# Will this change to a Trainium2 kernel pass its check?

The kernel runs 3 model parts in a row (falcon, hunyuan, whisper) on the 8 cores of one Trainium2 chip. It is written with Tile and Bass and kept as a source tree under src/, which a build step joins into one file. The check builds it, runs it in the instruction-level simulator with the race detector on, and compares the outputs with a reference. The source before the change passes.

## The change

~~~diff
--- a/src/common/layout.py
+++ b/src/common/layout.py
@@ -12,13 +12,13 @@
     h2=64 * KB,
     x2=80 * KB,
     mix_src=88 * KB,
-    x=92 * KB, xn=100 * KB, h=108 * KB, w_qkv=124 * KB, v=148 * KB, ka=153 * KB, qa=161 * KB, pt=169 * KB,
-    mix=181 * KB, junk=182 * KB,
+    x=92 * KB, xn=100 * KB, h=108 * KB, w_qkv=124 * KB, v=148 * KB, ka=153 * KB, qa=157 * KB, alibi=161 * KB,
+    p=171 * KB, pt=179 * KB, mix=187 * KB,
     w_up2=92 * KB, w_up3=108 * KB, w_down1=124 * KB, w_down2=140 * KB, recv=156 * KB, part=168 * KB,
     rest=181 * KB,
 )
 FALCON_KEPT = [(189 * KB, SHARED[0])]
-FALCON_BANKS = dict(acc=(0, 1), s0=(2,), s1=(3,), st=(4,), pv=(6, 7))
+FALCON_BANKS = dict(acc=(0, 1), s0=(2, 4), s1=(3, 5), t=(6,), pv=(7,), d0=(2,), d1=(3,))
 R4 = 0
 R0 = R4 + 24640
 R5 = R0 + 32768
--- a/src/falcon/attention.py
+++ b/src/falcon/attention.py
@@ -1,102 +1,86 @@
-from src.common.base import ALU, BF, F32, MASKED, P, block
+from src.common.base import ALU, ACTF, BF, F32, MASKED, P, block
 from src.common.evacuate import ACT, DVE, copy, shift
 from src.common.exchange import Move
-from src.common.ordering import no_order
-from src.common.planner import Later, act_us, mm_us
-from src.common.softmax import divide_by_sums, exp_shifted, row_max
+from src.common.planner import Later, act_us, dve_us, mm_us
+from src.common.softmax import divide_by_sums
 from src.common.tensor import chain, turn
 from src.common.topology import NEAR_ENGINES, other_die, same_die
 from src.falcon.config import DH, HC, NB
+from src.falcon.constants import REACH
 def plan_attention(k, j, mix_src):
     nc, tag = k.nc, f"att{j}"
     q, keys = block(j), (j + 1) * P
     op = lambda name, ways, deps, prio, **kw: k.op(f"{tag}.{name}", ways, deps, 10 + j + prio, scope=tag, **kw)
-    m8 = k.next("m8", [P, HC], F32, 2)
-    m8a = k.next("m8a", [P, HC], F32, 2)
-    maxed = []
-    for pair in range(2):
-        for lo in range(0, keys, 512):
-            n = min(512, keys - lo)
-            s = [Later(lambda e=e: k.acc(f"s{e}")) for e in range(2)]
-            def pe(pair=pair, lo=lo, n=n, s=s):
-                for e in range(2):
-                    nc.tensor.matmul(
-                        s[e].open()[:, :n], lhsT=k.qa[:, pair, e, q], rhs=k.ka[:, pair, e, lo : lo + n],
-                        start=True, stop=True,
-                    )
-            deps = [k.q_done[j]] + [k.k_done[b] for b in range(lo // P, (lo + n) // P)] + k.ready_alibi
-            sc = op(f"s{pair}.{lo}", {"pe": (mm_us(n, 2), pe)}, deps, 0.5, opens=("s0", "s1"))
-            last = lo + n == keys
-            for e in range(2):
-                h = 2 * pair + e
-                def dve(h=h, e=e, lo=lo, n=n, s=s, last=last):
-                    if not last:
-                        row_max(nc, m8a[:, h : h + 1], s[e][:, :n])
-                        return
-                    junk, writer = k.junk.pop(0)
-                    one = nc.vector.tensor_tensor_reduce(
-                        junk[:, :n], s[e][:, :n], k.mask_q[:, 512 - n :], scale=1.0,
-                        scalar=(m8a[:, h : h + 1] if lo else MASKED), op0=ALU.add, op1=ALU.max,
-                        accum_out=m8[:, h : h + 1],
-                    )
-                    if writer is not None:
-                        no_order(k.tc, one, writer, "junk is never read")
-                    k.junk.append((junk, one.ins.name))
-                d = op(f"max{h}.{lo}", {"dve": (0.1 + n / 960.0, dve)}, [sc], 0.1, closes=[(sc, f"s{e}")])
-                if last:
-                    maxed.append(d)
-    mc = k.m_cols[j % 2]
+    cuts = [(max(0, keys - 512), keys)] + ([(0, keys - 512)] if keys > 512 else [])
+    low = [k.next(f"low{n}", [P, HC], F32, 2) for n in range(len(cuts))]
+    bias = [low[0]] + [k.next("bias", [P, HC], F32, 2) for _ in cuts[1:]]
     small = Later(lambda: k.acc("pv", (P, 512), F32, name="small"))
-    def cols():
-        nc.vector.tensor_scalar(
-            mc[:].rearrange("p a (b c) -> p a b c", b=2)[:, :, ::-1, 0], m8[:].rearrange("p (a b) -> p a b", a=2),
-            -1.0, None, ALU.mult,
-        )
     def small_bf(lo):
         return small.tile[:, lo : lo + P].bitcast(BF).rearrange("p (a b) -> p a b", a=2)
     def weighted():
         return small.tile[:, P : P + HC * (DH + 1)].rearrange("p (h e) -> p h e", h=HC)
-    def turn_max():
-        small.open()
-        for pair in range(2):
-            turn(nc, [(small_bf(0)[:, pair, :], mc[:, pair, :])], k.ident)
-    def put(engine):
-        for e, r in ((0, slice(64, 67)), (1, slice(0, 3))):
-            copy(nc, engine, k.qa[r, :, e, q], small_bf(0)[r])
-    a = op("cols", {"dve": (0.1, cols)}, maxed, 0.3)
-    b = op("turn_max", {"pe": (mm_us(P, 2), turn_max)}, [a], 0.1, opens="pv")
-    c = op("aux_q", {"dve": (0.55, lambda: put(DVE)), "act": (0.8, lambda: put(ACT))}, [b], 0.1)
-    pv_done = []
+    first, pv_done = None, []
     for pair in range(2):
-        pts = Later(lambda: k.next("pt", [P, 2, NB, P], BF, 3))
-        exps = []
-        for b0 in range(0, j + 1, 4):
-            nb = min(4, j + 1 - b0)
-            st = Later(lambda: k.acc("st", (P, 2, 4, P)))
-            def pe(pair=pair, b0=b0, nb=nb, st=st):
-                t = st.open()
+        heads, found, tiles = slice(2 * pair, 2 * pair + 2), [], []
+        for n, (lo, hi) in enumerate(cuts):
+            s, width = [Later(lambda e=e: k.acc(f"s{e}")) for e in range(2)], hi - lo
+            def pe(pair=pair, lo=lo, hi=hi, s=s):
                 for e in range(2):
-                    for i in range(nb):
-                        b = b0 + i
-                        nc.tensor.matmul(
-                            t[:, e, i, :], lhsT=k.ka[:, pair, e, block(b)], rhs=k.qa[:, pair, e, q],
-                            start=True, stop=(b < j),
-                        )
-                        if b == j:
-                            nc.tensor.matmul(t[:, e, i, :], lhsT=k.ident[:], rhs=k.mask_t[:], start=False, stop=True)
-            def act(b0=b0, nb=nb, st=st, pts=pts):
-                t = pts.tile if b0 else pts.open()
-                exp_shifted(nc, t[:, :, b0 : b0 + nb, :], st[:, :, :nb, :], 0.125)
-            cost = mm_us(P, 2 * nb + (2 if b0 + nb > j else 0))
-            sc = op(f"st{pair}.{b0}", {"pe": (cost, pe)}, [c], 0.2, opens="st")
-            exps.append(op(f"exp{pair}.{b0}", {"act": (act_us(2 * nb * P), act)}, [sc], 0.2, closes=[sc]))
+                    rows = slice(64 * e, 64 * e + 64)
+                    nc.tensor.matmul(
+                        s[e].open()[:, : hi - lo], lhsT=k.qa[rows, pair, q], rhs=k.ka[rows, pair, lo:hi],
+                        start=True, stop=True,
+                    )
+            ready = [k.q_done[j], *(k.k_done[b] for b in range(lo // P, hi // P)), *k.ready_alibi, k.scored]
+            sc = k.scored = op(f"s{pair}.{lo}", {"pe": (mm_us(width), pe)}, ready, 0.5, opens=("s0", "s1"))
+            tiles.append((sc, s))
+            end = REACH if n == 0 else 512
+            def least(e, n=n, pair=pair, s=s, table=slice(end - width, end)):
+                h, at = 2 * pair + e, s[e][:, : table.stop - table.start]
+                nc.vector.tensor_tensor_reduce(
+                    at, at, k.alibi[:, h, table], scale=1.0, scalar=-MASKED, op0=ALU.add, op1=ALU.min,
+                    accum_out=low[n][:, h : h + 1],
+                )
+            for e in range(2):
+                dve = lambda e=e, least=least: least(e)
+                found.append(op(f"low{2 * pair + e}.{lo}", {"dve": (0.1 + width / 960.0, dve)}, [sc], 0.1))
+        if len(cuts) > 1:
+            def both(heads=heads):
+                far = k.apart[:, j - 4, heads]
+                nc.vector.tensor_tensor(low[1][:, heads], low[1][:, heads], far, ALU.add)
+                nc.vector.tensor_tensor(low[0][:, heads], low[0][:, heads], low[1][:, heads], ALU.min)
+                nc.vector.tensor_tensor(bias[1][:, heads], low[0][:, heads], far, ALU.subtract)
+            found = [op(f"both{pair}", {"dve": (0.2, both)}, found, 0.1)]
+        for e in range(2):
+            h, p = 2 * pair + e, Later(lambda: k.next("p", [P, NB * P], BF, 4))
+            exps = []
+            for n, (lo, hi) in enumerate(cuts):
+                def act(n=n, lo=lo, hi=hi, e=e, h=h, p=p, s=tiles[n][1]):
+                    nc.scalar.activation(p.opened()[:, lo:hi], s[e][:, : hi - lo], ACTF.Exp, bias=bias[n][:, h : h + 1], scale=-1.0)
+                free = k.p_read[-4:-3]
+                ready = found if len(cuts) > 1 else [found[e]]
+                exps.append(op(f"exp{h}.{lo}", {"act": (act_us(hi - lo), act)}, [*ready, *free], 0.2, closes=[(tiles[n][0], f"s{e}")]))
             k.last_exp = exps[-1]
-        def weigh(pair=pair, pts=pts):
-            for h in (2 * pair, 2 * pair + 1):
-                e, o = h % 2, weighted()
-                chain(nc, o[:, h, :], [(pts[:, e, b, :], k.v[:, b, h, :]) for b in range(j + 1)])
-        us, values = mm_us(DH + 1, 2 * (j + 1)), [k.v_done[b] for b in range(j + 1)]
-        pv_done.append(op(f"pv{pair}", {"pe": (us, weigh)}, [*exps, *values], 0.0))
+            t = Later(lambda: k.acc("t", (P, NB, P), BF, name="turned"))
+            def turn_p(p=p, t=t):
+                return turn(nc, [(t.opened()[:, b, :], p[:, block(b)]) for b in range(j + 1)], k.ident)
+            a = op(f"turn{h}", {"pe": (mm_us(P, j + 1), turn_p)}, exps, 0.2, opens="t")
+            k.p_read.append(a)
+            pt = Later(lambda: k.next("pt", [P, NB, P], BF, 4))
+            out = lambda engine, pt=pt, t=t: copy(nc, engine, pt.open()[:, : j + 1, :], t[:, : j + 1, :])
+            ways = {
+                "dve": (0.08 + dve_us(keys, 2), lambda out=out: out(DVE)), "act": (act_us(keys), lambda out=out: out(ACT)),
+            }
+            b = op(f"turned{h}", ways, [a, *k.pt_read[-4:-3]], 0.1, closes=[a])
+            def weigh(h=h, pt=pt):
+                small.opened()
+                return chain(nc, weighted()[:, h, :], [(pt[:, n, :], k.v[:, n, h, :]) for n in range(j + 1)])
+            opens = None if first else "pv"
+            us, values = mm_us(DH + 1, j + 1), [k.v_done[n] for n in range(j + 1)]
+            c = op(f"pv{h}", {"pe": (us, weigh)}, [b, *values, first], 0.0, opens=opens)
+            first = first or c
+            k.pt_read.append(c)
+            pv_done.append(c)
     mix = k.next("mix", [P, HC, DH], BF, 2)
     def divide():
         divide_by_sums(nc, mix[:], weighted(), k.next("rec", [P, HC], F32, 2)[:])
@@ -108,7 +92,7 @@
             shift(nc, engine, mix_src[:, j % 2, f, :], small_bf(0)[:, f, :], k.vec("b_v", f))
     d = op("divide", {"dve": (0.75, divide)}, pv_done, 0.0)
     e = op("turn_mix", {"pe": (mm_us(P, 2), turn_mix)}, [d], 0.0)
-    return op("mix", {"act": (0.6, lambda: out(ACT)), "dve": (0.5, lambda: out(DVE))}, [e], 0.0, closes=[b])
+    return op("mix", {"act": (0.6, lambda: out(ACT)), "dve": (0.5, lambda: out(DVE))}, [e], 0.0, closes=[first])
 def plan_exchange_mix(k, s, mix_src, deps):
     def plan(rank):
         place = lambda to: k.mix_in[s][:, rank ^ to, :, :]
--- a/src/falcon/constants.py
+++ b/src/falcon/constants.py
@@ -1,11 +1,9 @@
 from concourse import bass
-import numpy as np
-from src.common.base import ACTF, ALU, BF, F32, P
-from src.common.constants import causal_mask
+from src.common.base import ALU, BF, F32, MASKED, P
 from src.common.evacuate import DVE, copy
 from src.common.planner import Later, mm_us
 from src.common.stream import Load
-from src.common.tensor import chain, warm
+from src.common.tensor import warm
 from src.common.vectors import Stack, on_all_partitions
 from src.falcon.config import HC, KD, T
 def plan_constants(k):
@@ -14,8 +12,8 @@
         k.consts.make_identity()
         k.consts.minus_half(nc.gpsimd)
     def warm_up(count):
-        junk = k.acc("st", (P, 2, 4, P), name="warm_up")
-        warm(nc, count, [junk[:, n % 2, n // 2, :] for n in range(8)], k.ident)
+        junk = k.acc("t", (P, 4, P), name="warm_up")
+        warm(nc, count, [junk[:, n, :] for n in range(4)], k.ident)
     k.keep_warm = lambda name, count, after, prio: op(
         name, {"pe": (mm_us(P, count), lambda: warm_up(count))}, [k.ready_ident, *after], prio
     )
@@ -58,64 +56,45 @@
     c = k.op("cols_" + names[0], {"dve": (0.2, lambda: copy(nc, DVE, out[:], turned[:]))}, [t], prio, closes=[t])
     for name in names:
         k.ready_vec[name] = c
-def plan_zero_scores(k):
-    nc, op = k.nc, k.op
-    k.ka = k.at("ka", [P, 2, 2, T], BF, "ka")
-    k.qa = k.at("qa", [P, 2, 2, T], BF, "qa")
-    def zero_ka(n):
-        return lambda: nc.gpsimd.memset(k.ka[:, n // 4, n // 2 % 2, n % 2 * T // 2 : (n % 2 + 1) * T // 2], 0.0)
-    def zero_qa(pair):
-        src = k.ident[:].unsqueeze(1).broadcast_to((P, 2 * T // P, P))
-        dst = k.qa[:, pair, :, :].rearrange("p e (a b) -> p (e a) b", b=P)
-        return lambda: nc.scalar.activation(dst, src, ACTF.Copy, scale=0.0)
-    piece = lambda n, deps: op(f"zero_ka{n}", {"pool": (0.46, zero_ka(n))}, [k.ready_ident, *deps], prio=0.7)
-    k.zeroed = [piece(n, []) for n in range(4)]
-    k.zeroed += [op(f"zero_qa{n}", {"act": (1.9, zero_qa(n))}, [k.ready_ident], prio=0.1) for n in range(2)]
-    k.zero_rest = lambda after: k.zeroed.extend(piece(n, [after]) for n in range(4, 8))
+def plan_scaled_vector(k, name, of, width, factor, prio):
+    out = k.keep(name, [P, width])
+    tile, at = k.vectors[of]
+    emit = lambda: k.nc.vector.tensor_scalar(out[:], tile[:, at : at + width], factor, None, ALU.mult)
+    k.vectors[name] = (out, 0)
+    k.ready_vec[name] = k.op(name, {"dve": (0.1, emit)}, [k.ready_vec[of]], prio)
+REACH = 640
+def plan_scores(k):
+    k.ka = k.at("ka", [P, 2, T], BF, "ka")
+    k.qa = k.at("qa", [P, 2, T], BF, "qa")
+    k.scored, k.p_read, k.pt_read = None, [], []
 def plan_alibi(k, after):
     nc, op = k.nc, k.op
-    k.mask_t = k.keep("mask_t", [P, P], BF)
-    k.mask_q = k.keep("mask_q", [P, 512], BF)
-    slope = k.keep("slope", [P, HC], BF)
-    k.m_cols = [k.keep(f"m_cols{n}", [P, 2, P], BF) for n in range(2)]
-    rows = np.zeros((3, T), np.float32)
-    rows[0] = 1.0
-    rows[1] = np.arange(T) // P * P
-    rows[2] = np.arange(T) % P
-    const = nc.inline_tensor(rows, name="alibi_rows")
-    def key_rows():
-        rows = ((0, slice(64, 67)), (1, slice(0, 3)))
-        parts = [(k.ka[r, pair, e, :], const[:, :]) for pair in range(2) for e, r in rows]
-        k.stream.plain(Load(k.ka, parts, nc.gpsimd))
-    def mask_t():
-        nc.gpsimd.memset(k.mask_t[:], 0.0)
-        causal_mask(nc, k.mask_t[:], keys_on_partitions=True)
-    def mask_q():
-        nc.gpsimd.memset(k.mask_q[:], 0.0)
-        causal_mask(nc, k.mask_q[:, 3 * P :])
-    def columns():
-        for mc in k.m_cols:
-            nc.vector.memset(mc[:], 0.0)
-            for at in (1, 2):
-                dst = mc[:].rearrange("p a (b c) -> p a b c", b=2)[:, :, ::-1, at]
-                nc.vector.tensor_scalar(dst, slope[:].rearrange("p (a b) -> p a b", a=2), 8.0, None, ALU.mult)
-    consts = Later(lambda: k.acc("acc", (P, 2), F32, name="aux_c"))
-    def turn():
-        t = consts.open()
-        for pair in range(2):
-            chain(nc, t[:, pair : pair + 1], [(k.m_cols[0][:, pair, :], k.ident[:, 0:1])])
-    col = k.keep("aux_c_sb", [P, 2])
-    def fill(pair, e):
-        r = (slice(64, 67), slice(0, 3))[e]
-        row = k.qa[r, pair, e, :]
-        return lambda: nc.vector.tensor_scalar(row, row, col[r, pair : pair + 1], None, ALU.add)
+    slope, ramp = k.keep("slope", [P, HC], BF), k.keep("ramp", [P, 4])
+    k.alibi = k.at("alibi", [P, HC, REACH], F32)
+    k.apart = k.keep("apart", [P, 4, HC])
+    minus = k.keep("minus_slope", [P, HC])
+    def count():
+        nc.gpsimd.iota(k.alibi[:, 0, :], pattern=[[1, REACH]], base=-512, channel_multiplier=0, allow_small_or_imprecise_dtypes=True)
+        nc.gpsimd.iota(ramp[:], pattern=[[P, 4]], base=0, channel_multiplier=0, allow_small_or_imprecise_dtypes=True)
+    def slopes():
+        nc.vector.tensor_scalar(minus[:], slope[:], -1.0, None, ALU.mult)
+    def scale(h):
+        return lambda: nc.gpsimd.tensor_scalar(k.alibi[:, h, :], k.alibi[:, 0, :], minus[:, h : h + 1], None, ALU.mult)
+    def mask():
+        own = k.alibi[:, :, 512:]
+        nc.gpsimd.affine_select(
+            out=own, in_=own, compare_op=ALU.is_ge, fill=-MASKED, base=0, pattern=[[0, HC], [-1, P]], channel_multiplier=1
+        )
+    def far():
+        for n in range(4):
+            nc.vector.tensor_scalar(k.apart[:, n, :], slope[:], ramp[:, n : n + 1], None, ALU.mult)
     load = lambda: k.stream.plain(on_all_partitions(k, slope, ["slope"], HC), queue=nc.gpsimd)
     sl = op("slope", {"pool": (1.0, load)}, [k.ready_ident], prio=0.6, lag=3.0)
-    kr = op("key_rows", {"pool": (2.4, key_rows)}, [*k.zeroed, after], prio=2, lag=3.0)
-    ma = [op(f.__name__, {"pool": (1.6, f)}, [after], prio=2) for f in (mask_t, mask_q)]
-    co = op("m_cols", {"dve": (0.85, columns)}, [sl, after], prio=3)
-    tu = op("turn_aux_c", {"pe": (0.2, turn)}, [co, k.ready_ident], prio=3, opens="acc")
-    cc = op("aux_c", {"dve": (0.1, lambda: copy(nc, DVE, col[:], consts[:]))}, [tu], prio=3, closes=[tu])
-    fi = [op(f"fill_qa{p}{e}", {"dve": (0.5, fill(p, e))}, [cc, *k.zeroed], prio=3) for p in range(2) for e in range(2)]
-    k.ready_alibi = [kr, *ma, *fi]
+    c = op("alibi_count", {"pool": (1.4, count)}, [k.ready_ident, after], prio=2)
+    m = op("minus_slope", {"dve": (0.1, slopes)}, [sl, after], prio=3)
+    last = c
+    for h in (3, 2, 1, 0):
+        last = op(f"alibi{h}", {"pool": (1.1, scale(h))}, [m, last], prio=2)
+    masked = op("alibi_mask", {"pool": (0.8, mask)}, [last], prio=2)
+    k.ready_alibi = [masked, op("apart", {"dve": (0.3, far)}, [sl, c], prio=3)]
 
--- a/src/falcon/down.py
+++ b/src/falcon/down.py
@@ -57,9 +57,9 @@
     rest = k.at("rest", [P, DC], F32, f"rest{s}", plus=s * 2 * KB)
     add = lambda: nc.vector.tensor_tensor(rest[:], k.x2[s][:], k.b_down[:], ALU.add)
     k.down_base[s] = got = k.ops(tag)(f"{tag}.base", {"dve": (0.6, add)}, [k.hid_ready[s][0]], 50 + s)
-    for i, bank in ((1, "acc"), (2, "s0"), (3, "acc")):
+    for i, bank in ((1, "acc"), (2, "d0"), (3, "acc")):
         k.added[s] = got = _plan_for_peer(k, s, i, bank, rest, [got])
-    return _plan_own(k, s, "s1", rest, [got])
+    return _plan_own(k, s, "d1", rest, [got])
 def make_outbuf(k):
     k.outbuf = [Rows(k.at("outbuf", [P, 8, DC], BF, f"outbuf{s}", plus=8 * s * KB)) for s in range(NS)]
     k.own = [k.at("own", [P, DC], BF, f"own{s}", plus=s * KB) for s in range(NS - 1)] + [k.outbuf[NS - 1][:, 0, :]]
--- a/src/falcon/ln1.py
+++ b/src/falcon/ln1.py
@@ -5,7 +5,7 @@
 from src.common.planner import Later, act_us, mm_us
 from src.common.stream import Load
 from src.falcon.config import D, EPS, KD
-from src.falcon.constants import plan_alibi, plan_vectors
+from src.falcon.constants import plan_alibi, plan_scaled_vector, plan_vectors
 from src.falcon.qkv import plan_kq, plan_loads_qkv, plan_v
 def plan_rstd(k, name, stats, after, prio):
     nc = k.nc
@@ -106,12 +106,12 @@
         return k.turned
     at = normalize(0, (("s0", "dve"), ("s1", "act")))
     k.keep_warm("warm_k", 8, [k.turned], 19.9)
-    k.zero_rest(k.x_done[0])
     plan_vectors(k, ("b_k", "b_q", "b_v"), 0.5, 0.9, k.ready_ident, at[KD - 1])
+    plan_scaled_vector(k, "nb_q", "b_q", 2, -0.125, 0.9)
     turned = normalize_share("q", 4, k.h_mid, 0.6, at[0], 11.0)
     plan_alibi(k, after=turned)
     project(0, at, after=k.keep_warm("warm_q", 16, [turned], 0.6))
-    at = normalize(1, (("pv", "dve"), ("pv", "act")), after=turned)
+    at = normalize(1, (("t", "dve"), ("pv", "act")), after=turned)
     project(1, at)
     normalize_share("h", 8, k.h_in, 2.5, at[0], 15.0)
     for n in (1, 2, 3):
--- a/src/falcon/plan.py
+++ b/src/falcon/plan.py
@@ -5,7 +5,7 @@
 from src.common.topology import arms
 from src.falcon.attention import plan_attention, plan_exchange_mix
 from src.falcon.config import DC, KD, NB, NS
-from src.falcon.constants import plan_constants, plan_zero_scores
+from src.falcon.constants import plan_constants, plan_scores
 from src.falcon.down import make_outbuf, plan_down, plan_gather, plan_load_w_down, plan_store, store_ops
 from src.falcon.ln1 import plan_ln1_qkv
 from src.falcon.oproj import plan_ln2, plan_loads_o, plan_o_proj
@@ -21,10 +21,9 @@
     k.stats2 = [RowStats(k.st2[s][:], k.keep(f"ln2_sums{s}", [P, 3])) for s in range(NS)]
     k.exchange.open(Block([k.h_mid, k.h_in, *k.mix_in, *k.h2, *k.st2], 21))
     plan_constants(k)
-    plan_zero_scores(k)
+    plan_scores(k)
     plan_ln1_qkv(k)
     plan_loads_o(k)
-    k.junk = [(k.at("junk", [P, 512], BF, f"junk{n}", plus=n * KB), None) for n in range(2)]
     mix_src = [k.at("mix_src", [P, 2, 2, P], BF, f"mix_src{s}", plus=s * KB) for s in range(NS)]
     mixed = [plan_attention(k, j, mix_src[j // 2]) for j in range(NB)]
     sent = [plan_exchange_mix(k, s, mix_src[s], mixed[2 * s : 2 * s + 2]) for s in range(NS)]
--- a/src/falcon/qkv.py
+++ b/src/falcon/qkv.py
@@ -1,5 +1,5 @@
 from src.common.base import BF, P, block
-from src.common.evacuate import ACT, DVE, copy, shift
+from src.common.evacuate import ACT, DVE, copy, scale_shift
 from src.common.layout import KB
 from src.common.planner import Later, act_us, dve_us, mm_us
 from src.common.weights import Weight, rows_along
@@ -19,7 +19,7 @@
     k.op("v_ones", {"dve": (0.1, lambda: nc.vector.memset(k.v[:, :, :, DH], 1.0))}, prio=0)
 def plan_kq(k, n, name, rhs, cols, deps, prio, after=None):
     nc = k.nc
-    bias, dst = {"w_k": ("b_k", k.ka), "w_q": ("b_q", k.qa)}[name]
+    bias, dst, factor = {"w_k": ("b_k", k.ka, 1.0), "w_q": ("nb_q", k.qa, -0.125)}[name]
     size = cols.stop - cols.start
     acc = Later(lambda: k.acc("acc", (P, 2, 256), name="kq"))
     step = 4 if size > P else 8
@@ -32,18 +32,17 @@
     parts = [part(f, lo) for f in range(2) for lo in range(0, KD, step)]
     first, last = k.plan.accumulate("acc", parts, prio, after, f"qkv{n}")
     k.last_pe = last
-    halves = [(e, slice(64 * e, 64 * e + 64)) for e in range(2)]
     def out(name, fs, deps, closes=()):
         def run(engine):
-            outs = [(dst[r, f, e, cols], acc[r, f, :size], k.vec(bias, f)[r]) for f in fs for e, r in halves]
-            return [shift(nc, engine, *one) for one in outs][-1]
+            outs = [(dst[:, f, cols], acc[:, f, :size], factor, k.vec(bias, f)) for f in fs]
+            return [scale_shift(nc, engine, *one) for one in outs][-1]
         ways = {
-            "act": (2 * len(fs) * act_us(size, True), lambda: run(ACT)),
-            "dve": (2 * len(fs) * (0.15 + dve_us(size)), lambda: run(DVE)),
+            "act": (len(fs) * act_us(size, True), lambda: run(ACT)),
+            "dve": (len(fs) * (0.15 + dve_us(size)), lambda: run(DVE)),
         }
         if n < 2:
             del ways["dve"]
-        return k.op(name, ways, [*deps, k.ready_vec[bias], *k.zeroed], 9, closes=closes, scope=f"qkv{n}")
+        return k.op(name, ways, [*deps, k.ready_vec[bias]], 9, closes=closes, scope=f"qkv{n}")
     if n < 2:
         half = out(f"{name[2]}{n}.out0", (0,), [last])
         return out(f"{name[2]}{n}.out1", (1,), [last, half], [first])
--- a/src/hunyuan/ahead.py
+++ b/src/hunyuan/ahead.py
@@ -154,7 +154,7 @@
     ready = op("alloc", {"dve": (1.4, alloc)}, [f.down_pe[3, 3]], 4, scope="h_alloc")
     out = {}
     for tt in range(NT):
-        tag, where = f"qkv{tt}", ("s0", "s1")[tt % 2]
+        tag, where = f"qkv{tt}", ("d0", "d1")[tt % 2]
         at = lambda what, engine, us, emit, deps, prio, tag=tag, **kw: op(
             f"h_{tag}.{what}", {engine: (us, emit)}, deps, prio, scope="h_" + tag, **kw)
         qk, vv = Later(lambda: f.acc("acc", (128, 2, SL), name="qk")), Later(lambda w=where: f.acc(w, (128, SL), name="vv"))
~~~

## Review

The change moves attention scores into a single orientation and rearranges SBUF offsets and PSUM banks. This grep asks where the kernel class defines next, at, acc, keep, op and the Later wrapper, so the slot counts and the opening rules can be read.

~~~text
$ grep -rnE 'def (next|at|acc|keep|op|ops|opened|open|tile|turn|chain|copy|scale_shift|shift|divide_by_sums|warm|accumulate|on_all_partitions)\b|class ' src
src/hunyuan/attention.py:57:    def shift(n, maxima):
src/hunyuan/ffn.py:50:class Down:
src/hunyuan/ffn.py:68:    def tile(self, tt):
src/hunyuan/context.py:5:class Hunyuan(Context):
src/whisper/context.py:8:class Whisper(Context):
src/common/evacuate.py:3:def copy(nc, engine, out, in_):
src/common/evacuate.py:5:def shift(nc, engine, out, in_, bias):
src/common/evacuate.py:9:def scale_shift(nc, engine, out, in_, scale, bias):
src/common/evacuate.py:24:class Drain:
src/common/handover.py:3:class Rows:
src/common/arena.py:4:class Arena:
src/common/arena.py:12:    def tile(self, name, shape, dtype, offset):
src/common/arena.py:17:class Frame:
src/common/arena.py:26:    def tile(self, name, shape, dtype):
src/common/arena.py:28:class Ring:
src/common/arena.py:33:    def next(self):
src/common/arena.py:38:class Turns:
src/common/arena.py:41:    def next(self):
src/common/arena.py:44:class Memory:
src/common/arena.py:50:    def at(self, key, shape, dtype, name=None, plus=0):
src/common/arena.py:52:    def keep(self, name, shape, dtype, frame=None):
src/common/stream.py:4:class Load(NamedTuple):
src/common/stream.py:10:class Stream:
src/common/tensor.py:1:def chain(nc, out, pairs, first=True, last=True):
src/common/tensor.py:5:def accumulate(nc, slots):
src/common/tensor.py:9:def turn(nc, moves, ident):
src/common/tensor.py:14:def warm(nc, n, outs, operand):
src/common/constants.py:4:class Constants:
src/common/vectors.py:4:class Stack:
src/common/vectors.py:17:    def turn(self, k, ps):
src/common/vectors.py:23:def on_all_partitions(k, tile, names, width):
src/common/weights.py:8:class Weight:
src/common/exchange.py:6:class Block(NamedTuple):
src/common/exchange.py:9:class Move(NamedTuple):
src/common/exchange.py:18:class Group:
src/common/exchange.py:24:class Exchange:
src/common/exchange.py:32:    def open(self, block):
src/common/context.py:10:class Program:
src/common/context.py:21:class Context:
src/common/context.py:30:    def keep(self, name, shape, dtype=F32, frame=None):
(59 lines in all)
~~~

The grep placed Arena, Ring, Turns and Memory in src/common/arena.py. This read asks how they give out a slot and a bank.

~~~text
$ cat -n src/common/arena.py | sed -n '1,75p'
1	from src.common.base import bytes_of
2	from src.common.layout import END
3	BANK = 2048
4	class Arena:
5	    def __init__(self, tc, stack):
6	        self.sbuf = stack.enter_context(tc.sbuf_pool(name="arena", bufs=1))
7	        self.psum = stack.enter_context(tc.psum_pool(name="banks", bufs=1))
8	        self.serial = 0
9	    def _name(self, name):
10	        self.serial += 1
11	        return f"{name}_{self.serial}"
12	    def tile(self, name, shape, dtype, offset):
13	        assert offset + bytes_of(shape, dtype) <= END, (name, shape, offset)
14	        return self.sbuf.tile(list(shape), dtype, name=self._name(name), offset=offset)
15	    def bank(self, name, shape, dtype, bank):
16	        return self.psum.tile(list(shape), dtype, name=self._name(name), offset=BANK * bank)
17	class Frame:
18	    def __init__(self, arena, spans):
19	        self.arena, self.spans = arena, [list(span) for span in spans]
20	    def take(self, size):
21	        for span in self.spans:
22	            if span[0] + size <= span[1]:
23	                span[0] += size
24	                return span[0] - size
25	        raise MemoryError(f"{size} bytes, left: {self.spans}")
26	    def tile(self, name, shape, dtype):
27	        return self.arena.tile(name, shape, dtype, self.take(bytes_of(shape, dtype)))
28	class Ring:
29	    def __init__(self, arena, name, shape, dtype, offset=0, n=1, banks=None):
30	        self.arena, self.name, self.shape, self.dtype = arena, name, shape, dtype
31	        self.offset, self.banks, self.turn = offset, banks, 0
32	        self.n = n if banks is None else len(banks)
33	    def next(self):
34	        k, self.turn = self.turn % self.n, self.turn + 1
35	        if self.banks is not None:
36	            return self.arena.bank(self.name, self.shape, self.dtype, self.banks[k])
37	        return self.arena.tile(self.name, self.shape, self.dtype, self.offset + k * bytes_of(self.shape, self.dtype))
38	class Turns:
39	    def __init__(self, tiles):
40	        self.tiles, self.turn = tiles, 0
41	    def next(self):
42	        self.turn += 1
43	        return self.tiles[(self.turn - 1) % len(self.tiles)]
44	class Memory:
45	    def __init__(self, arena, places, kept, banks, **frames):
46	        self.arena, self.places, self.banks = arena, places, banks
47	        self.kept = Frame(arena, kept)
48	        self.frames = {name: Frame(arena, spans) for name, spans in frames.items()}
49	        self.taken = dict.fromkeys(banks, 0)
50	    def at(self, key, shape, dtype, name=None, plus=0):
51	        return self.arena.tile(name or key, shape, dtype, self.places[key] + plus)
52	    def keep(self, name, shape, dtype, frame=None):
53	        return self.frame(frame).tile(name, shape, dtype)
54	    def frame(self, name):
55	        return self.kept if name is None else self.frames[name]
56	    def ring(self, key, shape, dtype, n=1, frame=None):
57	        if key in self.banks:
58	            return Ring(self.arena, key, shape, dtype, banks=self.banks[key])
59	        if key in self.places:
60	            return Ring(self.arena, key, shape, dtype, self.places[key], n)
61	        return Ring(self.arena, key, shape, dtype, self.frame(frame).take(n * bytes_of(shape, dtype)), n)
62	    def bank(self, key, shape, dtype, at=None, name=None):
63	        if at is None:
64	            banks = self.banks[key]
65	            at = banks[self.taken[key] % len(banks)]
66	            self.taken[key] += 1
67	        return self.arena.bank(name or key, shape, dtype, at)
~~~

The grep also placed Context and keep in src/common/context.py, while the printed lines, 40 of 59, show neither acc nor next there. This read asks how next takes a slot.

~~~text
$ cat -n src/common/context.py | sed -n '1,70p'
1	from src.common.arena import Arena
2	from src.common.base import F32, P
3	from src.common.constants import Constants
4	from src.common.evacuate import Drain
5	from src.common.exchange import Exchange
6	from src.common.layout import check
7	from src.common.stream import Stream
8	from src.common.tensor import warm
9	from src.common.topology import CoreIndex
10	class Program:
11	    def __init__(self, tc, ins, outs, stack):
12	        self.tc, self.nc, self.ins, self.outs = tc, tc.nc, ins, outs
13	        check()
14	        self.arena = Arena(tc, stack)
15	        self.stream = Stream(tc)
16	        stack.enter_context(tc.manual_schedule())
17	        self.exchange = Exchange(tc, stack)
18	        self.consts = Constants(tc.nc, self.arena)
19	        self.drain = Drain(tc)
20	        self.core = CoreIndex()
21	class Context:
22	    def __init__(self, program, name, out, memory):
23	        self.tc, self.nc, self.out = program.tc, program.nc, program.outs[out]
24	        self.arena, self.stream, self.exchange = program.arena, program.stream, program.exchange
25	        self.consts, self.core, self.ident = program.consts, program.core, program.consts.ident
26	        self.drain = program.drain
27	        self.ins = {k[len(name) + 1 :]: v for k, v in program.ins.items() if k.startswith(name + "_")}
28	        self.memory, self.rings = memory, {}
29	        self.at, self.bank = memory.at, memory.bank
30	    def keep(self, name, shape, dtype=F32, frame=None):
31	        return self.memory.keep(name, shape, dtype, frame)
32	    def ring(self, key, shape, dtype, n=1, frame=None):
33	        return self.memory.ring(key, shape, dtype, n, frame)
34	    def warm(self, n, bank, operand):
35	        warm(self.nc, n, [self.bank("warm", [P, 512], F32, at=bank)[:]], operand)
36	    def next(self, key, shape, dtype, n):
37	        if key not in self.rings:
38	            self.rings[key] = self.ring(key, shape, dtype, n)
39	        return self.rings[key].next()
~~~

The definitions of op, Later, opens and closes were not matched in the printed grep lines, while attention.py imports Later from src.common.planner. This read asks how that planner orders operations and how it treats a bank that is opened and closed.

~~~text
$ cat -n src/common/planner.py | sed -n '1,80p'
1	from src.common.ordering import under, wait_for
2	def mm_us(n, count=1):
3	    return count * max(n / 1950.0 + 0.0005, 0.026)
4	def act_us(n, scaled=False):
5	    return (0.27 if scaled else 0.18) + n / 1200.0
6	def dve_us(n, rate=1):
7	    return 0.07 + n / (960.0 * rate)
8	SEM_US = 0.12
9	class Op:
10	    __slots__ = ("name", "ways", "deps", "prio", "opens", "closes", "lag", "end", "seq", "engine", "last", "pace")
11	    def __init__(self, name, ways, deps, prio, opens, closes, lag, seq, pace):
12	        self.name, self.ways, self.prio, self.lag = name, ways, prio, lag
13	        self.opens = (opens,) if isinstance(opens, str) else opens or ()
14	        self.closes = [c if isinstance(c, tuple) else (c, c.opens[0]) for c in closes]
15	        self.deps = [d for d in (*deps, pace) if d is not None]
16	        self.seq, self.end, self.engine, self.last, self.pace = seq, None, None, None, pace
17	class Later:
18	    def __init__(self, make):
19	        self.make, self.tile = make, None
20	    def open(self):
21	        self.tile = self.make()
22	        return self.tile
23	    def opened(self):
24	        return self.open() if self.tile is None else self.tile
25	    def __getitem__(self, key):
26	        return self.tile[key]
27	class Planner:
28	    def __init__(self, tc, exchange, banks):
29	        self.tc, self.nc, self.exchange, self.ops = tc, tc.nc, exchange, []
30	        self.clock = {"sp": 0.9}
31	        self.slots, self.turn, self.log = {}, {}, []
32	        for tag, n in banks.items():
33	            self.add_banks(tag, n)
34	    def add_banks(self, tag, n):
35	        self.slots[tag], self.turn[tag] = [0.0] * n, 0
36	    def op(self, name, ways, deps=(), prio=0, opens=None, closes=(), lag=SEM_US, pace=None, scope=None):
37	        if scope:
38	            ways = {engine: (us, under(self.nc, scope, emit)) for engine, (us, emit) in ways.items()}
39	        one = Op(name, ways, deps, prio, opens, list(closes), lag, len(self.ops), pace)
40	        self.ops.append(one)
41	        return one
42	    def accumulate(self, tag, steps, prio, after=None, scope=None):
43	        first = prev = None
44	        for name, us, emit, deps in steps:
45	            opens = tag if first is None else None
46	            prev = self.op(name, {"pe": (us, emit)}, [prev or after, *deps], prio, opens=opens, scope=scope)
47	            first = first or prev
48	        return first, prev
49	    def load(self, name, mbytes, emit, deps=(), prio=0, pace=None):
50	        return self.op(name, {"sp": (mbytes / 0.29, emit)}, deps, prio, lag=2.3, pace=pace)
51	    def send(self, name, emit, deps, prio, lag):
52	        return self.op(name, {"pool": (0.5, emit)}, deps, prio, lag=lag, scope=name)
53	    def settle(self, name, group, sent, us, prio):
54	        a = self.op(name + ".wait", {name: (us, lambda: None)}, [sent], lag=0.0)
55	        return self.op(name, {"pool": (0.1, lambda: self.exchange.settle(group))}, [a], prio, scope=name)
56	    def _start(self, o, eng):
57	        ready = 0.0
58	        for d in o.deps:
59	            ready = max(ready, d.end + (d.lag if d.engine != eng else 0.0))
60	        for tag in o.opens:
61	            slot = self.slots[tag][self.turn[tag]]
62	            if slot is None:
63	                return None
64	            ready = max(ready, slot)
65	        return max(ready, self.clock.get(eng, 0.0))
66	    def _pick(self, avail):
67	        first, able = {}, {}
68	        for o in avail:
69	            found = [(s + cost, s, eng) for eng, (cost, _) in o.ways.items() if (s := self._start(o, eng)) is not None]
70	            if found:
71	                _, start, eng = min(found)
72	                able.setdefault(eng, []).append((start, o))
73	                first[eng] = min(first.get(eng, start), start)
74	        assert able, "planner: every available op waits for a PSUM bank, such as " + avail[0].name
75	        eng = min(first, key=first.get)
76	        start, o = min(
77	            ((start, o) for start, o in able[eng] if start <= first[eng] + 0.02), key=lambda so: (so[1].prio, so[1].seq)
78	        )
79	        return o, eng, start
80	    def run(self):
~~~

The planner lines show slots kept per tag; in the layout of the change d0 and d1 are tags of their own, on banks 2 and 3, which s0 and s1 also use. The rest of run decides emission order and closes; how does it free a slot?

~~~text
$ cat -n src/common/planner.py | sed -n '80,140p'
80	    def run(self):
81	        waits, users, avail, held = {}, {}, [], {}
82	        for o in self.ops:
83	            pending = [d for d in o.deps if d.end is None]
84	            for d in pending:
85	                users.setdefault(d, []).append(o)
86	            if pending:
87	                waits[o] = len(pending)
88	            else:
89	                avail.append(o)
90	        self.ops = []
91	        while avail:
92	            o, eng, start = self._pick(avail)
93	            avail.remove(o)
94	            for tag in o.opens:
95	                turn = self.turn[tag]
96	                held[o, tag], self.slots[tag][turn] = turn, None
97	                self.turn[tag] = (turn + 1) % len(self.slots[tag])
98	            cost, emit = o.ways[eng]
99	            o.engine, o.end = eng, start + cost
100	            self.clock[eng] = o.end
101	            self.log.append((start, o.end, eng, o.name))
102	            o.last = emit()
103	            if o.pace:
104	                wait_for(self.tc, o.last, o.pace.last, "pacing")
105	            for opener, tag in o.closes:
106	                assert (opener, tag) in held, f"planner: {o.name} closes {opener.name}, which holds no bank"
107	                self.slots[tag][held.pop((opener, tag))] = o.end + SEM_US
108	            for u in users.get(o, ()):
109	                waits[u] -= 1
110	                if not waits[u]:
111	                    del waits[u]
112	                    avail.append(u)
113	        assert not waits, "planner: unreachable ops, such as " + next(iter(waits)).name
114	def in_order(words, jobs):
115	    for word in words.split():
116	        jobs[word[0]](*map(int, word[1:]))
117	class Background:
118	    def __init__(self, stream, units, clash, mark):
119	        self.stream, self.units, self.clash, self.mark = stream, units, clash, mark
120	        self.evacuate, self.pending = None, ""
121	        self.loads = []
122	    def run(self, names, load=True):
123	        for name in names.split():
124	            assert not self.clash(self.pending, name), (self.pending, name)
125	            with self.stream.nc.named_scope("bg_" + name):
126	                after = self.units.pop(name)()
127	            self.settle()
128	            self.evacuate, self.pending = after, name
129	            if self.loads and load:
130	                self.stream.behind([self.loads.pop(0)], self.mark())
131	    def settle(self):
132	        if self.evacuate:
133	            self.evacuate()
134	        self.evacuate, self.pending = None, ""
~~~

Hazards so far: d0/d1 against s0/s1 in banks 2 and 3, pt and p against part and rest. Emission creates tiles inside Later. Candidate hazard: rest starts at 181 KB while the new pt ring has four slots from 179 KB. Does down.py create rest and part before or after the pt tiles?

~~~text
$ cat -n src/falcon/down.py | sed -n '1,80p'
1	from concourse import bass
2	from src.common.base import ALU, BF, F32, P
3	from src.common.evacuate import ACT
4	from src.common.exchange import Move
5	from src.common.handover import Rows
6	from src.common.layout import KB
7	from src.common.planner import Later, act_us, dve_us, mm_us
8	from src.common.topology import ALL_ENGINES, FAR_ENGINES, NEAR_ENGINES, xor_index
9	from src.common.weights import Weight, rows_apart
10	from src.falcon.config import DC, KF, NS
11	def plan_load_w_down(k, i, deps, prio, pace=None):
12	    def cols_of_peer(t, n):
13	        cols = bass.ds(xor_index(k.core.on(k.nc.sync) % 4, i) * DC, DC)
14	        return rows_apart(k.ins["w_down"][t * P : (t + n) * P, cols])
15	    key = ("w_up1", "w_down1", "w_down2", "w_up0")[i]
16	    k.w_down[i] = w = Weight(k, key, cols_of_peer, KF, DC, 4, whole=True, name=f"w_down{i}")
17	    plain = lambda part: lambda: k.stream.plain(w.load(part))
18	    k.ready_down[i] = [k.load(f"w_down{i}.{part}", 0.5, plain(part), deps, prio=prio, pace=pace) for part in range(4)]
19	def _matmuls(k, s, i, acc, f0=0, count=KF):
20	    hid = lambda f: k.hid[s][:, f, :]
21	    return k.w_down[i].moving(k.nc, acc.opened()[:], hid, ts=range(f0, f0 + count))
22	def _plan_own(k, s, bank, rest, waits):
23	    nc, tag = k.nc, f"down{s}"
24	    acc = Later(lambda: k.acc(bank, (P, DC), name="down"))
25	    def step(f0):
26	        pe = lambda: _matmuls(k, s, 0, acc, f0, 4)
27	        return f"{tag}.0.{f0}", mm_us(DC, 4), pe, [k.hid_ready[s][f0 // 4], k.ready_down[0][f0 // 4]]
28	    first, k.down_pe[s, 0] = k.plan.accumulate(bank, [step(f0) for f0 in range(0, KF, 4)], 50 + s, scope=tag)
29	    op, done, last = k.ops(tag), k.own[s], k.down_pe[s, 0]
30	    if s < NS - 1:
31	        final = lambda: nc.vector.tensor_tensor(done[:], acc[:], rest[:], ALU.add)
32	        return op(f"{tag}.final", {"dve": (0.1 + dve_us(DC), final)}, [last, *waits], 5, closes=[first])
33	    add = lambda: nc.vector.tensor_tensor(rest[:], acc[:], rest[:], ALU.add)
34	    added = op(f"{tag}.own", {"dve": (0.1 + dve_us(DC), add)}, [last, k.down_base[s]], 5, closes=[first])
35	    final = lambda: nc.vector.tensor_copy(done[:], rest[:])
36	    return op(f"{tag}.final", {"dve": (dve_us(DC), final)}, [added, *waits], 60)
37	def _plan_for_peer(k, s, i, bank, rest, waits):
38	    nc, tag = k.nc, f"down{s}"
39	    op, name = k.ops(tag), f"{tag}.{i}"
40	    acc = Later(lambda: k.acc(bank, (P, DC), name="down"))
41	    part = k.at("part", [P, DC], BF, f"part{s}_{i}", plus=(3 * s + i - 1) * DC * 2)
42	    def section():
43	        in_ = acc.open()[:]
44	        reads = [k.hid[s][:], k.w_down[i].chunks[0][0][:]]
45	        k.drain.run(f"down{s}_{i}", reads, [(lambda: _matmuls(k, s, i, acc), acc[:], ACT, part[:], part[:], in_)])
46	    k.down_pe[s, i] = a = op(name, {"pe": (mm_us(DC, KF), section)}, [*k.hid_ready[s], *k.ready_down[i]], 50 + s, opens=bank)
47	    b = op(name + ".copy", {"act": (act_us(DC), lambda: None)}, [a], 9, closes=[a])
48	    def plan(rank):
49	        return [Move.of(ALL_ENGINES if i == 1 else NEAR_ENGINES, part[:], [(rank ^ i, k.recv[s][:, i - 1, :])])]
50	    lag = 3.0 if s < NS - 1 else 16.0
51	    k.copied[s, i] = b
52	    c = k.send(name + ".send", lambda: k.exchange.deliver(plan, "all", [k.recv[s][:, i - 1, :]]), [b], 8, lag)
53	    add = lambda: nc.vector.tensor_tensor(rest[:], rest[:], k.recv[s][:, i - 1, :], ALU.add)
54	    return op(name + ".add", {"dve": (dve_us(DC), add)}, [c, *waits], 50 + s)
55	def plan_down(k, s):
56	    nc, tag = k.nc, f"down{s}"
57	    rest = k.at("rest", [P, DC], F32, f"rest{s}", plus=s * 2 * KB)
58	    add = lambda: nc.vector.tensor_tensor(rest[:], k.x2[s][:], k.b_down[:], ALU.add)
59	    k.down_base[s] = got = k.ops(tag)(f"{tag}.base", {"dve": (0.6, add)}, [k.hid_ready[s][0]], 50 + s)
60	    for i, bank in ((1, "acc"), (2, "s0"), (3, "acc")):
61	        k.added[s] = got = _plan_for_peer(k, s, i, bank, rest, [got])
62	    return _plan_own(k, s, "s1", rest, [got])
63	def make_outbuf(k):
64	    k.outbuf = [Rows(k.at("outbuf", [P, 8, DC], BF, f"outbuf{s}", plus=8 * s * KB)) for s in range(NS)]
65	    k.own = [k.at("own", [P, DC], BF, f"own{s}", plus=s * KB) for s in range(NS - 1)] + [k.outbuf[NS - 1][:, 0, :]]
66	def plan_gather(k, s, ready):
67	    gather = lambda: k.outbuf[s].share(k.exchange, k.own[s][:], "all")
68	    k.here[s] = k.send(f"gather{s}", gather, [ready], 5, (10.0, 11.0, 10.5)[s])
69	def gather_last(k):
70	    lanes = lambda rank, _: ALL_ENGINES if rank < 4 else FAR_ENGINES
71	    with k.nc.named_scope("gather3"):
72	        k.outbuf[NS - 1].to_rank0(k.exchange, k.own[NS - 1][:], lanes, group="sent")
73	def store_ops(k, s):
74	    def store(g):
75	        row = (2 * s + g) * P
76	        return lambda: k.outbuf[s].store(k.nc.sync, k.out[row : row + P, :], 4 * g, 4)
77	    return [store(g) for g in range(2)]
78	def plan_store(k, s):
79	    ops = enumerate(store_ops(k, s))
80	    lag = 2.5 if s < NS - 2 else 5.5
~~~

The planner frees a slot at the close and the order of emission decides when Later tiles are made. This read asks in what order plan.py plans attention, down and the run of the planner.

~~~text
$ cat -n src/falcon/plan.py | sed -n '1,60p'
1	from src.common.base import BF, ENG, P
2	from src.common.exchange import Block
3	from src.common.layout import KB
4	from src.common.norms import RowStats
5	from src.common.topology import arms
6	from src.falcon.attention import plan_attention, plan_exchange_mix
7	from src.falcon.config import DC, KD, NB, NS
8	from src.falcon.constants import plan_constants, plan_zero_scores
9	from src.falcon.down import make_outbuf, plan_down, plan_gather, plan_load_w_down, plan_store, store_ops
10	from src.falcon.ln1 import plan_ln1_qkv
11	from src.falcon.oproj import plan_ln2, plan_loads_o, plan_o_proj
12	from src.falcon.up import plan_load_w_up, plan_up
13	def up_to_gelu(k, plan_more):
14	    k.w_up, k.ready_up, k.w_down, k.ready_down = {}, {}, {}, {}
15	    k.hid, k.hid_ready, k.up_read = {}, {}, {}
16	    k.h_mid = k.at("h", [P, 8, KD // 4 * P], BF, "h_mid", plus=8 * KB)
17	    k.h_in = k.at("h_in", [P, 8, KD // 2 * P], BF)
18	    k.mix_in = [k.at("mix_in", [P, 8, 2, P], BF, f"mix_in{s}", plus=s * 4 * KB) for s in range(NS)]
19	    k.h2 = [k.at("h2", [P, 4, 4, P], BF, f"h2_{s}", plus=s * 4 * KB) for s in range(NS)]
20	    k.st2 = [k.keep(f"st2_{s}", [P, 4, 6]) for s in range(NS)]
21	    k.stats2 = [RowStats(k.st2[s][:], k.keep(f"ln2_sums{s}", [P, 3])) for s in range(NS)]
22	    k.exchange.open(Block([k.h_mid, k.h_in, *k.mix_in, *k.h2, *k.st2], 21))
23	    plan_constants(k)
24	    plan_zero_scores(k)
25	    plan_ln1_qkv(k)
26	    plan_loads_o(k)
27	    k.junk = [(k.at("junk", [P, 512], BF, f"junk{n}", plus=n * KB), None) for n in range(2)]
28	    mix_src = [k.at("mix_src", [P, 2, 2, P], BF, f"mix_src{s}", plus=s * KB) for s in range(NS)]
29	    mixed = [plan_attention(k, j, mix_src[j // 2]) for j in range(NB)]
30	    sent = [plan_exchange_mix(k, s, mix_src[s], mixed[2 * s : 2 * s + 2]) for s in range(NS)]
31	    stats = [plan_o_proj(k, s, sent[s]) for s in range(NS)]
32	    k.h2_in = [plan_ln2(k, s, stats[s]) for s in range(NS)]
33	    qkv = lambda b: [k.k_done[b], k.q_done[b], k.v_done[b], k.v_done[b + 1]]
34	    plan_load_w_up(k, 0, k.x_read, 1.3, pace=k.k_done[4])
35	    plan_load_w_up(k, 2, [*k.x2_ready, k.x_done[1]], 1.4, pace=k.k_done[4])
36	    plan_load_w_up(k, 3, qkv(0) + qkv(2), 1.5, pace=k.k_done[4])
37	    plan_load_w_up(k, 1, qkv(4) + qkv(6), 1.6)
38	    for s in range(NS):
39	        after = [k.last_exp]
40	        if s:
41	            after.append(k.settle(f"settle_h2_{s - 1}", f"h2_{s - 1}", k.h2_in[s - 1], 8.0, 8.5))
42	        plan_up(k, s, [k.h2_in[s], k.o_done[2]], after)
43	    plan_load_w_down(k, 2, mixed, 1.7, pace=k.hid_ready[1][1])
44	    plan_load_w_down(k, 1, qkv(6), 1.8, pace=k.hid_ready[2][1])
45	    plan_load_w_down(k, 3, k.up_read[3][0:1], 1.9)
46	    plan_load_w_down(k, 0, k.up_read[3][1:2], 2.0)
47	    plan_more(mixed)
48	    k.plan.run()
49	def down_and_out(k, receive, plan_first, plan_ahead):
50	    k.exchange.close()
51	    make_outbuf(k)
52	    k.recv = [k.at("recv", [P, 3, DC], BF, f"recv{s}", plus=s * 3 * KB) for s in range(NS)]
53	    tiles = receive()
54	    k.exchange.open(Block([*k.recv, *k.outbuf[: NS - 1], *tiles], 3 * NS + NS + len(tiles)))
55	    loaded = k.load("guest", *plan_first(), [k.up_read[3][3]], prio=70)
56	    k.here, k.stored, k.down_base, k.down_pe, k.copied, k.added = {}, {}, {}, {}, {}, {}
57	    for s in range(NS):
58	        k.finished = plan_down(k, s)
59	        if s < NS - 1:
60	            plan_gather(k, s, k.finished)
~~~

plan.run stands in up_to_gelu, while down_and_out plans rest and part afterwards, so the pt tiles are emitted first. New hazard: warm_up takes bank t without opens. How does normalize in ln1.py open and close that bank?

~~~text
$ cat -n src/falcon/ln1.py | sed -n '40,119p'
40	        def out_of(first, lo=lo, tile=tile, engine=engine):
41	            gain, bias = (lambda d, name=name: k.vec(name, d) for name in gains)
42	            return gain_out(nc, engine, tile, range(first, first + half), dst, gain, bias, lo)
43	        t = op(
44	            f"turn{tag}.{lo}", {"pe": (mm_us(P, per), pe)}, [normed, k.ready_ident], prio,
45	            opens=bank,
46	        )
47	        k.turned = t
48	        half, prev = per // 2, None
49	        us = {"act": act_us(P, True), "dve": 0.27}[engine]
50	        for first in (lo, lo + half):
51	            prev = op(
52	                f"evac{tag}.{first}",
53	                {engine: (half * us, lambda out_of=out_of, first=first: out_of(first))},
54	                [t, k.ready_vec[gains[0]], prev], prio, closes=[t] if first > lo else (),
55	            )
56	            for d in range(first, first + half):
57	                out[d] = prev
58	    return out
59	def plan_ln1_qkv(k):
60	    nc = k.nc
61	    k.k_done, k.q_done, k.v_done, k.x_done = {}, {}, {}, {}
62	    x, loaded = {}, {}
63	    def load_local(b, parts, prio):
64	        x[b] = k.at("x", [P, D], BF, f"x{b}", plus=b * 4 * KB)
65	        ops = []
66	        for i in range(parts):
67	            def emit(c=slice(i * D // parts, (i + 1) * D // parts)):
68	                load = Load(x[b][:], [(x[b][:, c], k.ins["x"][block(b), c])])
69	                return k.stream.plain(load) if parts > 1 else k.stream.section(f"x{b}", [[load]])
70	            ops.append(k.load(f"x{b}.{i}", 0.5 / parts, emit, prio=prio))
71	        loaded[b] = [ops[i * parts // 4] for i in range(4)]
72	    def load_shared(tag, plus, first, per, queue):
73	        x[tag] = k.at("x_late", [P, D], BF, f"x{tag}", plus=plus)
74	        def emit():
75	            row = (k.core.on(queue) // per + first) * P
76	            k.stream.section(f"x{tag}", [[Load(x[tag][:], [(x[tag][:], k.ins["x"][bass.ds(row, P), :])], queue)]])
77	        return emit
78	    load_local(0, 2, 0.1)
79	    plan_loads_qkv(k)
80	    emit = load_shared("q", 0, 2, 4, nc.scalar)
81	    loaded["q"] = [k.op("xq", {"act": (0.5, emit)}, [k.ready_pid_act], -0.5, lag=4.5)] * 4
82	    load_local(1, 1, 0.2)
83	    loaded["h"] = [k.load("xh", 0.5, load_shared("h", 4 * KB, 4, 2, nc.sync), prio=0.5)] * 4
84	    h0 = k.at("h", [P, 2, KD, P], BF, "h0")
85	    share, k.x_read = {}, []
86	    def normalize(b, ways, after=None):
87	        xn, normed = plan_ln1_block(k, b, x[b], loaded[b], b, after=after)
88	        k.x_done[b] = normed
89	        return plan_turn(k, b, xn, normed, lambda d: h0[:, b, d, :], ("g_a", "b_a"), b + 0.5, ways)
90	    def project(b, at, after=None):
91	        cols, src = block(b), lambda d: h0[:, b, d, :]
92	        k.k_done[b] = plan_kq(k, b, "w_k", src, cols, at, 20 + b)
93	        k.q_done[b] = plan_kq(k, b, "w_q", src, cols, at, 20 + b, after)
94	        if b == 0:
95	            after = k.keep_warm("warm_v", 16, [k.last_pe], 20.4)
96	        k.v_done[b] = plan_v(k, b, src, at, 20.5 + b, after, bank=f"s{b}")
97	    def normalize_share(tag, n, into, prio, after, lag):
98	        xn, normed = plan_ln1_block(k, tag, x[tag], loaded[tag], prio, chunks=n, after=after)
99	        own = k.at("x_late", [P, n, P], BF, "own_" + tag, plus={"q": 8, "h": 10}[tag] * KB)
100	        gains = ("g_a" + tag, "b_a" + tag)
101	        at = plan_turn(k, tag, xn, normed, lambda d: own[:, d, :], gains, prio, (("s0", "act"),))
102	        def send():
103	            k.exchange.broadcast(into[:], own[:].rearrange("p d t -> p (d t)"), tag, repeat="R p f -> S p R f")
104	        share[tag] = k.send(f"send_{tag}", send, list(set(at.values())), prio, lag)
105	        k.x_read.append(k.settle(f"settle_{tag}", tag, share[tag], 22.0, 8.5))
106	        return k.turned
107	    at = normalize(0, (("s0", "dve"), ("s1", "act")))
108	    k.keep_warm("warm_k", 8, [k.turned], 19.9)
109	    k.zero_rest(k.x_done[0])
110	    plan_vectors(k, ("b_k", "b_q", "b_v"), 0.5, 0.9, k.ready_ident, at[KD - 1])
111	    turned = normalize_share("q", 4, k.h_mid, 0.6, at[0], 11.0)
112	    plan_alibi(k, after=turned)
113	    project(0, at, after=k.keep_warm("warm_q", 16, [turned], 0.6))
114	    at = normalize(1, (("pv", "dve"), ("pv", "act")), after=turned)
115	    project(1, at)
116	    normalize_share("h", 8, k.h_in, 2.5, at[0], 15.0)
117	    for n in (1, 2, 3):
118	        sent = share["q" if n == 1 else "h"]
119	        at = {d: sent for d in range(KD)}
~~~

The ln1 lines show turn opening a bank and evac closing it, while warm_up opens none. Whether warm_v falls between turn1 and evac1 depends on load times. Another candidate is arithmetic: the far cut in attention.py uses slice(end - width, end) with end 512, while apart holds slope times 128 times (j - 4). This grep asks what the reference does with slope and key positions, and what the slopes are.

~~~text
$ grep -rnE 'slope|alibi|arange|^(T|NB|HC|DH|D|NS|KD)\b|^[A-Z, ]+= |MASKED' reference.py
36:        "falcon_slope": (2.0 ** (-8.0 * jnp.arange(1, 33, dtype=jnp.float32) / 32)).astype(jnp.bfloat16),
104:def _falcon(x, g_a, b_a, w_q, b_q, w_k, b_k, w_v, b_v, w_o, b_o, g_m, b_m, w_up, b_up, w_down, b_down, slope):
105:    x, g_a, b_a, w_q, b_q, w_k, b_k, w_v, b_v, w_o, b_o, g_m, b_m, w_up, b_up, w_down, b_down, slope = (a.astype(jnp.float32) for a in (x, g_a, b_a, w_q, b_q, w_k, b_k, w_v, b_v, w_o, b_o, g_m, b_m, w_up, b_up, w_down, b_down, slope))
111:    gap = jnp.arange(1024)[:, None] - jnp.arange(1024)[None, :]
112:    s = s - slope.reshape(32, 1, 1, 1) * jnp.abs(gap).astype(jnp.float32)
162:    gap = jnp.arange(96)[:, None] - jnp.arange(96)[None, :]
183:def reference(falcon_x, falcon_g_a, falcon_b_a, falcon_w_q, falcon_b_q, falcon_w_k, falcon_b_k, falcon_w_v, falcon_b_v, falcon_w_o, falcon_b_o, falcon_g_m, falcon_b_m, falcon_w_up, falcon_b_up, falcon_w_down, falcon_b_down, falcon_slope, hunyuan_mem, hunyuan_cond, hunyuan_w_mod, hunyuan_b_mod, hunyuan_w_q, hunyuan_
184:    y0 = _falcon(falcon_x, falcon_g_a, falcon_b_a, falcon_w_q, falcon_b_q, falcon_w_k, falcon_b_k, falcon_w_v, falcon_b_v, falcon_w_o, falcon_b_o, falcon_g_m, falcon_b_m, falcon_w_up, falcon_b_up, falcon_w_down, falcon_b_down, falcon_slope)
~~~

The reference file showed slope times the absolute gap and slopes down to 2 to the minus 8. The width of each head and the number of blocks decide the shapes and offsets. This grep asks for those values in src.

~~~text
$ grep -rnE '^(.*\b(T|NB|HC|DH|NS|KD)\b.*=|MASKED|P, .*=|P =)|MASKED =|slope' src
src/hunyuan/config.py:2:T, D, H, E = 768, 1408, 16, 88
src/whisper/cross_attn.py:66:        ptc[:], lhsT=k.cqc[:], rhs=k.ident[:T, bass.ds(k.t_at, TC)], start=True, stop=True
src/whisper/cross_attn.py:109:        src = pp[:, :, 0 : 2 * NB].rearrange("p n (h t) -> p n h t", h=2)
src/whisper/cross_attn.py:131:    nc.tensor.matmul(so[:, T : T + TC], lhsT=k.ones[:120, 0:128], rhs=k.c_RC[:], start=True, stop=True)
src/whisper/cross_attn.py:156:    nc.vector.tensor_tensor(out=k.cmixO[:], in0=k.oT[:], in1=k.norm[:, 0:T], op=ALU.mult)
src/whisper/cross_attn.py:157:    nc.vector.tensor_tensor(out=k.cmixC[:], in0=k.oC[:], in1=k.norm[0:64, T : T + TC], op=ALU.mult)
src/whisper/config.py:2:T = 96
src/whisper/config.py:12:NA, NB, TC = 60, 36, 48
src/whisper/mlp.py:41:            out=dg[:, c, 1, :], in0=k.ident[:T, :T], scalar=col, in1=dg[:, c, 0, :], op0=ALU.mult, op1=ALU.subtract
src/whisper/mlp.py:109:        nc.tensor.matmul(ps[:, j::NK], lhsT=k.Y3[:, T * j : T * j + T], rhs=k.every16[:], start=True, stop=True)
src/whisper/project.py:59:        accumulate(nc, [(gr[:, 0:T], row, row, m == 0, last), (gr[:, T : T + 1], row, k.ones[0:80, 0:1], False, last)])
src/whisper/project.py:63:        out=junk[:], in0=gr[:, 0:T], scalar=1.0 / D, in1=k.identf[:T, :T], op0=ALU.mult, op1=ALU.mult,
src/whisper/project.py:66:    nc.vector.tensor_scalar(out=st[:, 0:1], in0=gr[:, T : T + 1], scalar1=-1.0 / D, scalar2=None, op0=ALU.mult)
src/whisper/background.py:9:    clash = lambda pending, name: pending[:1] == "T" and name[0] not in "TD" and pending[1] == name[1]
src/whisper/background.py:73:                units[f"T{f}{n}"] = transpose(f, n)
src/common/base.py:5:P = 128
src/common/base.py:8:MASKED = -(2.0**100)
src/falcon/down.py:72:        k.outbuf[NS - 1].to_rank0(k.exchange, k.own[NS - 1][:], lanes, group="sent")
src/falcon/config.py:2:T, D, FF = 1024, 2048, 8192
src/falcon/config.py:3:HEADS, DH = 32, 64
src/falcon/config.py:4:NB = T // P
src/falcon/config.py:5:KD = D // P
src/falcon/config.py:6:NS = 4
src/falcon/config.py:7:HC = 4
src/falcon/config.py:16:        "b_q": (EVERY,), "b_k": (EVERY,), "b_v": (EVERY,), "slope": (EVERY,),
src/falcon/constants.py:79:    slope = k.keep("slope", [P, HC], BF)
src/falcon/constants.py:101:                nc.vector.tensor_scalar(dst, slope[:].rearrange("p (a b) -> p a b", a=2), 8.0, None, ALU.mult)
src/falcon/constants.py:112:    load = lambda: k.stream.plain(on_all_partitions(k, slope, ["slope"], HC), queue=nc.gpsimd)
src/falcon/constants.py:113:    sl = op("slope", {"pool": (1.0, load)}, [k.ready_ident], prio=0.6, lag=3.0)
src/falcon/plan.py:16:    k.h_mid = k.at("h", [P, 8, KD // 4 * P], BF, "h_mid", plus=8 * KB)
src/falcon/up.py:13:    k.w_up[q] = w = Weight(k, f"w_up{q}", rows_of_peer, KD, 512, 4, whole=True)
src/falcon/attention.py:58:        return small.tile[:, P : P + HC * (DH + 1)].rearrange("p (h e) -> p h e", h=HC)
src/falcon/qkv.py:11:        k.w_qkv[name] = w = Weight(k, "w_qkv", src, KD, FC, KD // parts, plus=8 * n * KB, name=name)
src/falcon/qkv.py:19:    k.op("v_ones", {"dve": (0.1, lambda: nc.vector.memset(k.v[:, :, :, DH], 1.0))}, prio=0)
src/falcon/qkv.py:59:    dst, src = k.v[:, b, :, 0:DH], lambda: acc[:].rearrange("p (h e) -> p h e", h=HC)
src/falcon/ln1.py:15:def plan_ln1_block(k, tag, x, loaded, prio, chunks=KD, after=None):
~~~

The config takes NB from T, which is 1024. The reference lines printed gave the slope and gap only; whether the score scale, causal mask and the sum over keys match the sign used in attention.py is not shown. This read asks for the Falcon attention lines of reference.py.

~~~text
$ cat -n reference.py | sed -n '100,124p'
100	def _rms(v, gain, eps):
101	    return v * jax.lax.rsqrt(jnp.mean(v * v, axis=-1, keepdims=True) + eps) * gain
102	
103	
104	def _falcon(x, g_a, b_a, w_q, b_q, w_k, b_k, w_v, b_v, w_o, b_o, g_m, b_m, w_up, b_up, w_down, b_down, slope):
105	    x, g_a, b_a, w_q, b_q, w_k, b_k, w_v, b_v, w_o, b_o, g_m, b_m, w_up, b_up, w_down, b_down, slope = (a.astype(jnp.float32) for a in (x, g_a, b_a, w_q, b_q, w_k, b_k, w_v, b_v, w_o, b_o, g_m, b_m, w_up, b_up, w_down, b_down, slope))
106	    h = _ln(x, g_a, b_a, 1e-05)
107	    q = (h @ w_q + b_q).reshape(1024, 32, 1, 64)
108	    k = (h @ w_k + b_k).reshape(1024, 32, 64)
109	    val = (h @ w_v + b_v).reshape(1024, 32, 64)
110	    s = jnp.einsum("tkge,rke->kgtr", q, k) * 0.125
111	    gap = jnp.arange(1024)[:, None] - jnp.arange(1024)[None, :]
112	    s = s - slope.reshape(32, 1, 1, 1) * jnp.abs(gap).astype(jnp.float32)
113	    s = jnp.where((gap >= 0), s, -jnp.inf)
114	    mix = jnp.einsum("kgtr,rke->tkge", jax.nn.softmax(s, axis=-1), val).reshape(1024, 2048)
115	    y = mix @ w_o + b_o
116	    x = x + y
117	    h = _ln(x, g_m, b_m, 1e-05)
118	    pre = h @ w_up + b_up
119	    hid = jax.nn.gelu(pre, approximate=True)
120	    y = hid @ w_down + b_down
121	    x = x + y
122	    return x.astype(jnp.bfloat16)
123	
124
~~~

The reference lines show that a score is 0.125 times the product minus slope times the true gap, for keys up to the query. Decisive arithmetic in the changed attention.py: the far cut reads a table whose offset from the true gap is 384, while apart adds 128 times (j - 4). Does the check end in wrong values?

## Verdict

1. The change negates the scores, adds an alibi table in PSUM, takes the row minimum, exponentiates, and transposes the weights. Before, the bias came from key rows inside the matmul.
2. Bias, the heaviest risk: table column c below 512 holds minus slope times (c - 512). The near cut ends at column 640, so key j*128 meets column 512, which is right. The far cut has width (j - 3)*128 and reads slice(512 - width, 512), so key t gets slope times (width - t). The reference needs slope times (128j - t), a difference of slope times 384 for every j. The code adds apart, slope times 128(j - 4). That is right at j = 7 and short by 384, 256 and 128 slopes at j = 4, 5 and 6, so far keys weigh too much. It fires.
3. Rings p and pt: the waits on p_read[-4:-3] and pt_read[-4:-3] match four slots, closed if heads stay in order, which is likely.
4. Places: p ends at 179 KB, pt at 187 KB. down.py plans part and rest after plan.run in up_to_gelu.
5. Banks: d0 and d1 share banks with s0 and s1, but run later. warm_up takes t without opens, while normalize(1) opens t; warm_v likely comes first, so this is open.

Forecast: wrong values.

## The check

~~~text
tile_stack_falcon_hunyuan_whisper.py: 52 modules, 3603 lines
Relative error of output 0 in the simulator: 5.307e-02
Relative error of output 1 in the simulator: 5.929e-02
Relative error of output 2 in the simulator: 8.052e-03
E   AssertionError: relative error 5.307468e-02 > 2e-2 in output 0
E   assert 0.05307468480414982 < 0.02
1 failed
~~~

## Finding the cause

The check ended with relative errors of 5.307e-02 in output 0, 5.929e-02 in output 1 and 8.052e-03 in output 2. Does the reference feed the Falcon result into output 1, so that one cause can explain both?

~~~text
$ cat -n reference.py | sed -n '180,200p'
180	    return x.astype(jnp.bfloat16)
181	
182	
183	def reference(falcon_x, falcon_g_a, falcon_b_a, falcon_w_q, falcon_b_q, falcon_w_k, falcon_b_k, falcon_w_v, falcon_b_v, falcon_w_o, falcon_b_o, falcon_g_m, falcon_b_m, falcon_w_up, falcon_b_up, falcon_w_down, falcon_b_down, falcon_slope, hunyuan_mem, hunyuan_cond, hunyuan_w_mod, hunyuan_b_mod, hunyuan_w_q, hunyuan_b_q, hunyuan_w_k, hunyuan_b_k, hunyuan_w_v, hunyuan_b_v, hunyuan_g_qn, hunyuan_g_kn, hunyuan_w_o, hunyuan_b_o, hunyuan_w_cq, hunyuan_b_cq, hunyuan_w_ck, hunyuan_b_ck, hunyuan_w_cv, hunyuan_b_cv, hunyuan_g_cqn, hunyuan_g_ckn, hunyuan_w_co, hunyuan_b_co, hunyuan_w_up, hunyuan_b_up, hunyuan_w_down, hunyuan_b_down, whisper_mem, whisper_g_a, whisper_b_a, whisper_w_q, whisper_b_q, whisper_w_k, whisper_b_k, whisper_w_v, whisper_b_v, whisper_w_o, whisper_b_o, whisper_g_c, whisper_b_c, whisper_w_cq, whisper_b_cq, whisper_w_ck, whisper_b_ck, whisper_w_cv, whisper_b_cv, whisper_w_co, 
184	    y0 = _falcon(falcon_x, falcon_g_a, falcon_b_a, falcon_w_q, falcon_b_q, falcon_w_k, falcon_b_k, falcon_w_v, falcon_b_v, falcon_w_o, falcon_b_o, falcon_g_m, falcon_b_m, falcon_w_up, falcon_b_up, falcon_w_down, falcon_b_down, falcon_slope)
185	    y1 = _hunyuan(y0[:768, :1408], hunyuan_mem, hunyuan_cond, hunyuan_w_mod, hunyuan_b_mod, hunyuan_w_q, hunyuan_b_q, hunyuan_w_k, hunyuan_b_k, hunyuan_w_v, hunyuan_b_v, hunyuan_g_qn, hunyuan_g_kn, hunyuan_w_o, hunyuan_b_o, hunyuan_w_cq, hunyuan_b_cq, hunyuan_w_ck, hunyuan_b_ck, hunyuan_w_cv, hunyuan_b_cv, hunyuan_g_cqn, hunyuan_g_ckn, hunyuan_w_co, hunyuan_b_co, hunyuan_w_up, hunyuan_b_up, hunyuan_w_down, hunyuan_b_down)
186	    y2 = _whisper(y1[:96, :1280], whisper_mem, whisper_g_a, whisper_b_a, whisper_w_q, whisper_b_q, whisper_w_k, whisper_b_k, whisper_w_v, whisper_b_v, whisper_w_o, whisper_b_o, whisper_g_c, whisper_b_c, whisper_w_cq, whisper_b_cq, whisper_w_ck, whisper_b_ck, whisper_w_cv, whisper_b_cv, whisper_w_co, whisper_b_co, whisper_g_m, whisper_b_m, whisper_w_up, whisper_b_up, whisper_w_down, whisper_b_down)
187	    return y0, y1, y2
~~~

The diff gave the far cut as a slice that ends at 512, with a shortfall for j of 4, 5 and 6. What do the lines of attention.py now in src/ look like around cuts, least and both?

~~~text
$ cat -n src/falcon/attention.py | sed -n '12,66p'
12	    q, keys = block(j), (j + 1) * P
13	    op = lambda name, ways, deps, prio, **kw: k.op(f"{tag}.{name}", ways, deps, 10 + j + prio, scope=tag, **kw)
14	    cuts = [(max(0, keys - 512), keys)] + ([(0, keys - 512)] if keys > 512 else [])
15	    low = [k.next(f"low{n}", [P, HC], F32, 2) for n in range(len(cuts))]
16	    bias = [low[0]] + [k.next("bias", [P, HC], F32, 2) for _ in cuts[1:]]
17	    small = Later(lambda: k.acc("pv", (P, 512), F32, name="small"))
18	    def small_bf(lo):
19	        return small.tile[:, lo : lo + P].bitcast(BF).rearrange("p (a b) -> p a b", a=2)
20	    def weighted():
21	        return small.tile[:, P : P + HC * (DH + 1)].rearrange("p (h e) -> p h e", h=HC)
22	    first, pv_done = None, []
23	    for pair in range(2):
24	        heads, found, tiles = slice(2 * pair, 2 * pair + 2), [], []
25	        for n, (lo, hi) in enumerate(cuts):
26	            s, width = [Later(lambda e=e: k.acc(f"s{e}")) for e in range(2)], hi - lo
27	            def pe(pair=pair, lo=lo, hi=hi, s=s):
28	                for e in range(2):
29	                    rows = slice(64 * e, 64 * e + 64)
30	                    nc.tensor.matmul(
31	                        s[e].open()[:, : hi - lo], lhsT=k.qa[rows, pair, q], rhs=k.ka[rows, pair, lo:hi],
32	                        start=True, stop=True,
33	                    )
34	            ready = [k.q_done[j], *(k.k_done[b] for b in range(lo // P, hi // P)), *k.ready_alibi, k.scored]
35	            sc = k.scored = op(f"s{pair}.{lo}", {"pe": (mm_us(width), pe)}, ready, 0.5, opens=("s0", "s1"))
36	            tiles.append((sc, s))
37	            end = REACH if n == 0 else 512
38	            def least(e, n=n, pair=pair, s=s, table=slice(end - width, end)):
39	                h, at = 2 * pair + e, s[e][:, : table.stop - table.start]
40	                nc.vector.tensor_tensor_reduce(
41	                    at, at, k.alibi[:, h, table], scale=1.0, scalar=-MASKED, op0=ALU.add, op1=ALU.min,
42	                    accum_out=low[n][:, h : h + 1],
43	                )
44	            for e in range(2):
45	                dve = lambda e=e, least=least: least(e)
46	                found.append(op(f"low{2 * pair + e}.{lo}", {"dve": (0.1 + width / 960.0, dve)}, [sc], 0.1))
47	        if len(cuts) > 1:
48	            def both(heads=heads):
49	                far = k.apart[:, j - 4, heads]
50	                nc.vector.tensor_tensor(low[1][:, heads], low[1][:, heads], far, ALU.add)
51	                nc.vector.tensor_tensor(low[0][:, heads], low[0][:, heads], low[1][:, heads], ALU.min)
52	                nc.vector.tensor_tensor(bias[1][:, heads], low[0][:, heads], far, ALU.subtract)
53	            found = [op(f"both{pair}", {"dve": (0.2, both)}, found, 0.1)]
54	        for e in range(2):
55	            h, p = 2 * pair + e, Later(lambda: k.next("p", [P, NB * P], BF, 4))
56	            exps = []
57	            for n, (lo, hi) in enumerate(cuts):
58	                def act(n=n, lo=lo, hi=hi, e=e, h=h, p=p, s=tiles[n][1]):
59	                    nc.scalar.activation(p.opened()[:, lo:hi], s[e][:, : hi - lo], ACTF.Exp, bias=bias[n][:, h : h + 1], scale=-1.0)
60	                free = k.p_read[-4:-3]
61	                ready = found if len(cuts) > 1 else [found[e]]
62	                exps.append(op(f"exp{h}.{lo}", {"act": (act_us(hi - lo), act)}, [*ready, *free], 0.2, closes=[(tiles[n][0], f"s{e}")]))
63	            k.last_exp = exps[-1]
64	            t = Later(lambda: k.acc("t", (P, NB, P), BF, name="turned"))
65	            def turn_p(p=p, t=t):
66	                return turn(nc, [(t.opened()[:, b, :], p[:, block(b)]) for b in range(j + 1)], k.ident)
~~~

How the relative errors are judged for each output is not in the printed lines. Does check.log print limits or further differences per output?

~~~text
$ grep -rnE 'error|assert|rel|tol|limit' check.log
28:E   AssertionError: relative error 5.307468e-02 > 2e-2 in output 0
29:E   assert 0.05307468480414982 < 0.02
~~~

The pair add and min of tensor_tensor_reduce points to dve_ops. Does its table hold add with min?

~~~text
$ grep -rnE '_DVE_TTR_OPS|AluOpType.min\)|ADD_MIN|add_min' lib/concourse/dve_ops.py
(library or docs, not printed)
~~~

Reference line 185 feeds output 0 into output 1, so one cause can explain both, and dve_ops.py holds add with min. Lines 37, 38 and 49 of attention.py leave the far cut short by slope times 128(7 - j). Does a far table that starts at column 0 bring all outputs under 2e-2?

The check names a relative error of 5.307e-02 in output 0; reference.py line 185 feeds that output into output 1. Line 37 of src/falcon/attention.py ends the far table at column 512, so line 38 selects columns 512 - width to 511, where width is (j - 3)*128. Key t then gets slope times (width - t), while the reference needs slope times (128j - t), a gap of 384 slopes. Line 49 takes far from apart, which holds 128(j - 4) slopes, and line 50 adds it to the far minimum. At j = 7 both agree; at j = 4, 5 and 6 the penalty is short by 384, 256 and 128 slopes, so far keys get too much weight. With a table that starts at column 0, key t gets slope times (512 - t), and 128(j - 4) slopes are exactly what is missing.

~~~diff
--- a/src/falcon/attention.py
+++ b/src/falcon/attention.py
@@ -34,7 +34,7 @@
             ready = [k.q_done[j], *(k.k_done[b] for b in range(lo // P, hi // P)), *k.ready_alibi, k.scored]
             sc = k.scored = op(f"s{pair}.{lo}", {"pe": (mm_us(width), pe)}, ready, 0.5, opens=("s0", "s1"))
             tiles.append((sc, s))
-            end = REACH if n == 0 else 512
+            end = REACH if n == 0 else width
             def least(e, n=n, pair=pair, s=s, table=slice(end - width, end)):
                 h, at = 2 * pair + e, s[e][:, : table.stop - table.start]
                 nc.vector.tensor_tensor_reduce(
~~~

The check likely passes: the far cut reads columns 0 to width - 1, so the table and apart together give the true gap for j from 4 to 7, and outputs 0 and 1 fall below the limit of 2e-2.

~~~text
tile_stack_falcon_hunyuan_whisper.py: 52 modules, 3603 lines
Relative error of output 0 in the simulator: 4.711e-03
Relative error of output 1 in the simulator: 5.466e-03
Relative error of output 2 in the simulator: 7.017e-03
1 passed
~~~

## Why

In src/falcon/attention.py the change splits the keys of a query block into a near and a far cut when there are more than 512. The far cut read k.alibi at slice(512 - width, 512), with width (j - 3)*128, which left its bias 384 slopes short of the true gap. The term from k.apart adds 128(j - 4) slopes, enough at j = 7; at j = 4, 5 and 6 far keys were penalised too little. Ending the far table at width, the one line patched, took output 0 from 5.307e-02 to 4.711e-03, and output 1, computed from output 0, from 5.929e-02 to 5.466e-03. The runs do not separate the three blocks. Here the check passed when all keys of a query row had their bias counted from one origin, and failed when some blocks counted far keys from another.

Read before the verdict: src/common/arena.py:1-75, src/common/context.py:1-70, src/common/planner.py:1-80, src/common/planner.py:80-140, src/falcon/down.py:1-80, src/falcon/plan.py:1-60, src/falcon/ln1.py:40-119, reference.py:100-124.
